# Will this change to a Trainium2 kernel pass its check?

The kernel runs 3 model parts in a row (vith, minicpm2, bitnet) on the 8 cores of one Trainium2 chip. It is written with Tile and Bass and kept as a source tree under src/, which a build step joins into one file. The check builds it, runs it in the instruction-level simulator with the race detector on, and compares the outputs with a reference. The source before the change passes.

## The change

~~~diff
--- a/src/common/stream.py
+++ b/src/common/stream.py
@@ -1,5 +1,5 @@
 from src.common.section import section
-RING = 4
+RING = 6
 class Load:
     def __init__(self, name, src, stage, view=lambda t: t[:], cut=1):
         self.name, self.src, self.stage, self.view, self.cut = name, src, stage, view, cut
@@ -36,11 +36,13 @@
         for _ in range(count):
             with section(self.k, f"load_{self.issued}"):
                 self._issue()
-    def beside(self, count):
+    def beside(self, count, each=1):
         k = self.k
-        for _ in range(count):
+        while count > 0:
             if k.pe.count:
                 k.nc.sync.wait_ge(k.pe.sem, k.pe.count)
-            self._issue()
+            for _ in range(min(each, count)):
+                self._issue()
+            count -= each
             yield
 
--- a/src/schedule.py
+++ b/src/schedule.py
@@ -26,26 +26,26 @@
     weave(k, "warm_start", warm(k, 3, 1, 8))
 def _vith(k, stream):
     k.stage = "v_qkv"
-    weave(k, "v_qkv0", v_qkv.run(k, V0), (stream.beside(6), 0, 1))
-    weave(k, "v_qkv1", v_qkv.run(k, V1), (stream.beside(6), 0, 1))
+    weave(k, "v_qkv0", v_qkv.run(k, V0), (stream.beside(8, 2), 0, 1))
+    weave(k, "v_qkv1", v_qkv.run(k, V1), (stream.beside(9, 2), 0, 1))
     weave(k, "m_tables", m_tables.turn(k))
     weave(k, "b_tables", b_tables.build(k))
     k.stage = "v_attn"
-    weave(k, "v_attn0", v_attention.run(k, V0), (stream.beside(6), 0, 1), (warm(k, 0, 6, 3), 0, 1))
+    weave(k, "v_attn0", v_attention.run(k, V0), (stream.beside(10, 2), 0, 1), (warm(k, 0, 6, 3), 0, 1))
     weave(k, "v_oproj0", v_oproj.run(k, V0))
     v_oproj.share(k, V0)
-    weave(k, "v_attn1", v_attention.run(k, V1), (stream.beside(2), 0, 1), (warm(k, 0, 6, 3), 0, 1))
+    weave(k, "v_attn1", v_attention.run(k, V1), (stream.beside(8, 2), 0, 1), (warm(k, 0, 6, 3), 0, 1))
     weave(k, "v_norm0", v_norms.second(k, V0), (v_oproj.run(k, V1, banks=(0, 1, 3, 4)), 0, 1))
     v_norms.share(k, V0)
     v_oproj.share(k, V1)
     weave(k, "b_keys", b_cache.turns(k, [(lo, min(60, lo + 8), 3 + i % 5, i % 2 == 0) for i, lo in enumerate(range(0, 60, 8))]), (m_mlp.clear(k), 4, 1))
     k.stage = "v_mlp"
-    weave(k, "v_up0", v_mlp.up(k, V0, banks=(0, 1, 3, 4, 5), lag=4), (v_norms.second(k, V1), 1, 1), (stream.beside(6), 0, 1))
+    weave(k, "v_up0", v_mlp.up(k, V0, banks=(0, 1, 3, 4, 5), lag=4), (v_norms.second(k, V1), 1, 1))
     v_norms.share(k, V1)
-    weave(k, "v_down0", v_mlp.down(k, V0), (stream.beside(3), 0, 1))
+    weave(k, "v_down0", v_mlp.down(k, V0))
     v_oproj.share(k, V0)
-    weave(k, "v_up1", v_mlp.up(k, V1), (stream.beside(4), 0, 1))
-    weave(k, "v_down1", v_mlp.down(k, V1, every=5), (_v0_to_m(k), 0, 1), (stream.beside(2), 0, 1))
+    weave(k, "v_up1", v_mlp.up(k, V1))
+    weave(k, "v_down1", v_mlp.down(k, V1, every=5), (_v0_to_m(k), 2, 1))
     m_norms.share(k, A)
     m_norms.share(k, B)
     v_oproj.share(k, V1)
@@ -59,26 +59,26 @@
 def _minicpm2(k, stream):
     k.stage = "m_ab"
     weave(k, "m_qkva", warm(k, 3, 1, 8), (m_qkv.run(k, A), 0, 1), (m_norms.keep_input(k, A), 0, 1))
-    weave(k, "m_attna", m_attention.run(k, A), (m_qkv.run(k, B), 0, 1), (stream.beside(5), 0, 1))
+    weave(k, "m_attna", m_attention.run(k, A), (m_qkv.run(k, B), 0, 1), (stream.beside(8, 2), 0, 1), (v_output.turn(k, V0, (2, 2)), 0, 1))
+    v_output.store(k, V0)
     weave(k, "m_oproja", m_oproj.run(k, A))
     m_oproj.share(k, A)
-    weave(k, "m_firstc", _v1_to_m(k), (stream.beside(2), 0, 1), (m_norms.keep_input(k, B), 3, 1))
+    weave(k, "m_firstc", _v1_to_m(k), (m_norms.keep_input(k, B), 3, 1))
     m_norms.share(k, C)
     weave(k, "m_attnb0", m_attention.run(k, B, (0,)), (warm(k, 0, 4, 2), 0, 1))
     weave(k, "m_norm2a", m_norms.second(k, A), (m_norms.keep_input(k, C), 2, 1))
     m_norms.share(k, A)
-    weave(k, "m_attnb1", m_attention.run(k, B, (1,)), (v_output.turn(k, V0, (1, 2)), 0, 1), (warm(k, 0, 4, 3), 0, 1))
-    v_output.store(k, V0)
-    weave(k, "m_gatea", m_mlp.gate_up(k, A, every=12, lag=1), (m_attention.run(k, B, (2,)), 0, 1), (stream.beside(6), 0, 1))
+    weave(k, "m_attnb1", m_attention.run(k, B, (1,)), (v_output.turn(k, V1, (1, 2)), 0, 1), (warm(k, 0, 4, 3), 0, 1))
+    v_output.store(k, V1)
+    weave(k, "m_gatea", m_mlp.gate_up(k, A, every=12, lag=1), (m_attention.run(k, B, (2,)), 0, 1), (stream.beside(5), 0, 1))
     weave(k, "m_downa", m_mlp.down(k, A))
     m_oproj.share(k, A)
     weave(k, "m_oprojb", m_oproj.run(k, B, banks=(0, 1, 3, 4)))
     m_oproj.share(k, B)
-    weave(k, "m_qkvc", m_qkv.run(k, C), (v_output.turn(k, V1, (6, 7)), 0, 1))
+    weave(k, "m_qkvc", m_qkv.run(k, C))
     k.stage = "m_c"
     weave(k, "b_first", _a_to_bitnet(k))
     b_norms.share(k)
-    v_output.store(k, V1)
     weave(k, "m_attnc0", m_attention.run(k, C, (0,)), (m_output.turn(k, A, (1, 2)), 0, 1), (warm(k, 0, 4, 3), 0, 1))
 def _a_to_bitnet(k):
     yield from m_output.finish(k, A)
@@ -110,19 +110,19 @@
     b_norms.share(k)
     m_oproj.share(k, B)
     weave(k, "m_gatec0", m_mlp.gate_up(k, C, 0, 2, every=12), (stream.beside(4), 0, 1))
-    weave(k, "b_gate", b_mlp.gate(k), (stream.beside(4), 0, 1))
-    weave(k, "b_up", b_mlp.up(k), (m_output.finish(k, B), 1, 1))
+    weave(k, "m_finb", m_output.finish(k, B))
+    weave(k, "b_gate", b_mlp.gate(k), (m_output.turn(k, B, (6, 7)), 1, 1), (stream.beside(4), 0, 1))
+    m_output.store(k, B)
+    weave(k, "b_up", b_mlp.up(k))
     b_mlp.share(k)
     v_output.to_dram(k)
-    m_output.to_dram(k, A)
+    m_output.to_dram(k, A, B)
     k.stage = "tail"
-    weave(k, "m_gatec1", m_mlp.gate_up(k, C, 2, 4, every=12), (m_output.turn(k, B, (6, 7)), 0, 1))
+    weave(k, "m_gatec1", m_mlp.gate_up(k, C, 2, 4, every=12))
     weave(k, "b_down", b_down.run(k))
     b_down.store(k)
     weave(k, "m_downc", m_mlp.down(k, C, banks=(0, 1, 3, 4)))
     m_oproj.share(k, C)
-    m_output.store(k, B)
-    m_output.to_dram(k, B)
     weave(k, "m_finc", m_output.finish(k, C))
     weave(k, "m_rowsc", m_output.turn(k, C, (6, 7)))
     m_output.store_last(k, C)
--- a/src/vith/plan.py
+++ b/src/vith/plan.py
@@ -38,7 +38,7 @@
         (f"v_part{_n}", (128, CORES, TILES * _w), BF16, "v_attn", "v_mlp" if _p is V0 else "m_ab"),
         (f"v_rs{_n}", (128, CORES, TILES * _w), BF16, "start", "v_mlp" if _p is V0 else "m_ab"),
         (f"v_hid{_n}", (128, HID_TILES, _p.count), BF16, "v_mlp", "v_mlp"),
-        (f"v_y{_n}", (128, TILES, _w), BF16, "v_mlp", "m_ab" if _p is V0 else "m_c"),
+        (f"v_y{_n}", (128, TILES, _w), BF16, "v_mlp", "m_ab"),
     ]
 def _rows(name, p=128):
     return lambda k: k.ins[name][:, :].rearrange("(t p) m -> p t m", p=p)
~~~

## Review

The change raises RING from 4 to 6, groups stream issues, and moves output turns and stores. How does src/common/stream.py place, issue and guard its loads, and what does RING control?

~~~text
$ cat -n src/common/stream.py | sed -n '1,60p'
1	from src.common.section import section
2	RING = 4
3	class Load:
4	    def __init__(self, name, src, stage, view=lambda t: t[:], cut=1):
5	        self.name, self.src, self.stage, self.view, self.cut = name, src, stage, view, cut
6	    def pieces(self):
7	        return [(self, i) for i in range(self.cut)]
8	    def operands(self, k, i):
9	        dst, src = self.view(k.sb[self.name]), self.src(k)
10	        if self.cut == 1:
11	            return dst, src
12	        n = dst.shape[1]
13	        lo, hi = i * n // self.cut, (i + 1) * n // self.cut
14	        return dst[:, lo:hi], src[:, lo:hi]
15	class Stream:
16	    def __init__(self, k, loads, stages):
17	        self.k, self.stages = k, stages
18	        self.queue = [piece for load in loads for piece in load.pieces()]
19	        self.issued, self.counts = 0, {}
20	        self.ring = [k.tc.alloc_semaphore(f"load{i}") for i in range(RING)]
21	    def _issue(self):
22	        k, (load, i) = self.k, self.queue.pop(0)
23	        assert self.stages.index(load.stage) <= self.stages.index(k.stage), f"{load.name} is not due in {k.stage}"
24	        if self.counts.get("section") is not k.done:
25	            self.counts = {"section": k.done}
26	        slot = self.issued % RING
27	        sem, before = self.ring[slot], self.counts.get(slot, 0)
28	        if before:
29	            k.nc.sync.wait_ge(sem, before)
30	        dst, src = load.operands(k, i)
31	        k.nc.sync.dma_start(dst, src).then_inc(sem, 16)
32	        self.counts[slot] = before + 16
33	        k.done.setdefault((sem, before + 16), []).append(k.sb[load.name][:])
34	        self.issued += 1
35	    def now(self, count):
36	        for _ in range(count):
37	            with section(self.k, f"load_{self.issued}"):
38	                self._issue()
39	    def beside(self, count):
40	        k = self.k
41	        for _ in range(count):
42	            if k.pe.count:
43	                k.nc.sync.wait_ge(k.pe.sem, k.pe.count)
44	            self._issue()
45	            yield
~~~

Stream._issue (lines 21-34) cycles over RING semaphores, waits for the previous load on the same slot within a section, and asserts at line 23 that the load's stage has been reached. How do src/schedule.py stages, counts of beside and weave order fit together?

~~~text
$ cat -n src/schedule.py | sed -n '1,80p'
1	from src.bitnet import cache as b_cache, down as b_down, mix as b_mix, mlp as b_mlp, norms as b_norms, oproj as b_oproj, qkv as b_qkv, rope as b_rope, scores as b_scores, tables as b_tables
2	from src.common import consts, vectors
3	from src.common.matmul import warm
4	from src.common.parts import A, B, C, V0, V1
5	from src.common.section import weave
6	from src.minicpm2 import attention as m_attention, mlp as m_mlp, norms as m_norms, oproj as m_oproj, output as m_output, qkv as m_qkv, tables as m_tables
7	from src.vith import attention as v_attention, embed, mlp as v_mlp, norms as v_norms, oproj as v_oproj, output as v_output, qkv as v_qkv
8	STAGES = ["start", "v_qkv", "v_attn", "v_mlp", "m_ab", "m_c", "b_attn", "b_oproj", "b_mlp", "tail", "end"]
9	def _start(k, stream):
10	    embed.load(k)
11	    embed.load_vectors(k)
12	    weave(k, "vectors_clear", vectors.clear(k))
13	    consts.build(k)
14	    stream.now(3)
15	    vectors.load(k)
16	    weave(k, "embed", embed.turn(k))
17	    for half in (V0, V1):
18	        weave(k, f"v_first{half.name}", v_norms.first(k, half))
19	        v_norms.share(k, half)
20	    m_tables.load(k, k.nc.sync)
21	    b_tables.load(k, k.nc.sync)
22	    m_tables.build(k)
23	    weave(k, "vectors", vectors.turn(k, 3))
24	    for half in (V0, V1):
25	        weave(k, f"v_bias{half.name}", v_norms.add_bias(k, half, "vith_b_o"))
26	    weave(k, "warm_start", warm(k, 3, 1, 8))
27	def _vith(k, stream):
28	    k.stage = "v_qkv"
29	    weave(k, "v_qkv0", v_qkv.run(k, V0), (stream.beside(6), 0, 1))
30	    weave(k, "v_qkv1", v_qkv.run(k, V1), (stream.beside(6), 0, 1))
31	    weave(k, "m_tables", m_tables.turn(k))
32	    weave(k, "b_tables", b_tables.build(k))
33	    k.stage = "v_attn"
34	    weave(k, "v_attn0", v_attention.run(k, V0), (stream.beside(6), 0, 1), (warm(k, 0, 6, 3), 0, 1))
35	    weave(k, "v_oproj0", v_oproj.run(k, V0))
36	    v_oproj.share(k, V0)
37	    weave(k, "v_attn1", v_attention.run(k, V1), (stream.beside(2), 0, 1), (warm(k, 0, 6, 3), 0, 1))
38	    weave(k, "v_norm0", v_norms.second(k, V0), (v_oproj.run(k, V1, banks=(0, 1, 3, 4)), 0, 1))
39	    v_norms.share(k, V0)
40	    v_oproj.share(k, V1)
41	    weave(k, "b_keys", b_cache.turns(k, [(lo, min(60, lo + 8), 3 + i % 5, i % 2 == 0) for i, lo in enumerate(range(0, 60, 8))]), (m_mlp.clear(k), 4, 1))
42	    k.stage = "v_mlp"
43	    weave(k, "v_up0", v_mlp.up(k, V0, banks=(0, 1, 3, 4, 5), lag=4), (v_norms.second(k, V1), 1, 1), (stream.beside(6), 0, 1))
44	    v_norms.share(k, V1)
45	    weave(k, "v_down0", v_mlp.down(k, V0), (stream.beside(3), 0, 1))
46	    v_oproj.share(k, V0)
47	    weave(k, "v_up1", v_mlp.up(k, V1), (stream.beside(4), 0, 1))
48	    weave(k, "v_down1", v_mlp.down(k, V1, every=5), (_v0_to_m(k), 0, 1), (stream.beside(2), 0, 1))
49	    m_norms.share(k, A)
50	    m_norms.share(k, B)
51	    v_oproj.share(k, V1)
52	def _v0_to_m(k):
53	    yield from v_output.finish(k, V0)
54	    for part in (A, B):
55	        yield from m_norms.first(k, part, k.dve.count)
56	def _v1_to_m(k):
57	    yield from v_output.finish(k, V1)
58	    yield from m_norms.first(k, C, k.dve.count)
59	def _minicpm2(k, stream):
60	    k.stage = "m_ab"
61	    weave(k, "m_qkva", warm(k, 3, 1, 8), (m_qkv.run(k, A), 0, 1), (m_norms.keep_input(k, A), 0, 1))
62	    weave(k, "m_attna", m_attention.run(k, A), (m_qkv.run(k, B), 0, 1), (stream.beside(5), 0, 1))
63	    weave(k, "m_oproja", m_oproj.run(k, A))
64	    m_oproj.share(k, A)
65	    weave(k, "m_firstc", _v1_to_m(k), (stream.beside(2), 0, 1), (m_norms.keep_input(k, B), 3, 1))
66	    m_norms.share(k, C)
67	    weave(k, "m_attnb0", m_attention.run(k, B, (0,)), (warm(k, 0, 4, 2), 0, 1))
68	    weave(k, "m_norm2a", m_norms.second(k, A), (m_norms.keep_input(k, C), 2, 1))
69	    m_norms.share(k, A)
70	    weave(k, "m_attnb1", m_attention.run(k, B, (1,)), (v_output.turn(k, V0, (1, 2)), 0, 1), (warm(k, 0, 4, 3), 0, 1))
71	    v_output.store(k, V0)
72	    weave(k, "m_gatea", m_mlp.gate_up(k, A, every=12, lag=1), (m_attention.run(k, B, (2,)), 0, 1), (stream.beside(6), 0, 1))
73	    weave(k, "m_downa", m_mlp.down(k, A))
74	    m_oproj.share(k, A)
75	    weave(k, "m_oprojb", m_oproj.run(k, B, banks=(0, 1, 3, 4)))
76	    m_oproj.share(k, B)
77	    weave(k, "m_qkvc", m_qkv.run(k, C), (v_output.turn(k, V1, (6, 7)), 0, 1))
78	    k.stage = "m_c"
79	    weave(k, "b_first", _a_to_bitnet(k))
80	    b_norms.share(k)
~~~

Stream takes a list of loads and the stage names from its caller. Where in the whole of src/ are Load, Stream, RING, weave, section and the stage list defined and used?

~~~text
$ grep -rnE 'Load\(|Stream\(|RING|def weave|def section|STAGES|def warm|alloc_semaphore|def (store|turn|finish|to_dram|store_last)\b' src
src/main.py:8:from src.schedule import STAGES, run
src/main.py:15:    arena = Arena(nc, consts.ENTRIES + vectors.ENTRIES + norm.ENTRIES + vith.ENTRIES + minicpm2.ENTRIES + bitnet.ENTRIES, STAGES)
src/main.py:20:        run(k, Stream(k, vith.LOADS + bitnet.KEYS + minicpm2.LOADS + bitnet.LOADS, STAGES))
src/minicpm2/output.py:5:def finish(k, part):
src/minicpm2/output.py:8:def turn(k, part, banks):
src/minicpm2/output.py:10:def store(k, part):
src/minicpm2/output.py:12:def to_dram(k, *parts):
src/minicpm2/output.py:15:def store_last(k, part):
src/minicpm2/tables.py:17:def turn(k):
src/minicpm2/plan.py:63:    Load("m_wqkv", _tiles("minicpm2_w_q", cols=slice(0, 128)), "v_qkv", _part(0, 128)),
src/minicpm2/plan.py:64:    Load("m_wqkv", _tiles("minicpm2_w_k"), "v_qkv", _part(128, 192)),
src/minicpm2/plan.py:65:    Load("m_wqkv", _tiles("minicpm2_w_q", cols=slice(128, 192)), "v_qkv", _part(192, 256)),
src/minicpm2/plan.py:66:    Load("m_wqkv", _tiles("minicpm2_w_v"), "v_qkv", _part(256, 320)),
src/minicpm2/plan.py:67:    Load("m_wo01", lambda k: k.ins["minicpm2_w_o"][0:128, :], "v_attn"),
src/minicpm2/plan.py:68:    Load("m_wo2", lambda k: k.ins["minicpm2_w_o"][128:192, :], "v_attn", lambda t: t[0:64, :]),
src/minicpm2/plan.py:69:    Load("m_wgate", _tiles("minicpm2_w_gate"), "v_attn", cut=4),
src/minicpm2/plan.py:70:    Load("m_wup", _tiles("minicpm2_w_up"), "v_attn", cut=4),
src/minicpm2/plan.py:71:    Load("m_wdown", lambda k: k.ins["minicpm2_w_down"][0:384, :].rearrange("(t p) m -> p t m", p=128), "v_attn", lambda t: t[:, 0:3, :], cut=3),
src/minicpm2/plan.py:72:    Load("m_wdown", lambda k: k.ins["minicpm2_w_down"][384:480, :], "v_attn", lambda t: t[32:128, 3, :]),
src/schedule.py:8:STAGES = ["start", "v_qkv", "v_attn", "v_mlp", "m_ab", "m_c", "b_attn", "b_oproj", "b_mlp", "tail", "end"]
src/common/section.py:5:        self.sem, self.count = tc.alloc_semaphore(name), 0
src/common/section.py:24:def section(k, name):
src/common/section.py:33:def weave(k, name, main, *others):
src/common/stream.py:2:RING = 4
src/common/stream.py:20:        self.ring = [k.tc.alloc_semaphore(f"load{i}") for i in range(RING)]
src/common/stream.py:26:        slot = self.issued % RING
src/common/rows.py:2:def turn(k, out, y, banks):
src/common/vectors.py:19:    rows, sp, landed = k.sb["vec_rows"], k.nc.sync, k.tc.alloc_semaphore("vectors")
src/common/vectors.py:29:def turn(k, bank):
src/common/attention.py:4:RING = 3
src/common/attention.py:27:        if u - RING in turned:
src/common/attention.py:28:            wait(act, k.pe, turned[u - RING])
src/common/attention.py:29:        p = p_ring[0 : unit.rows, u % RING, 0 : unit.keys]
src/common/attention.py:31:    def turn(u):
src/common/attention.py:33:        p = p_ring[0 : unit.rows, u % RING, :]
src/common/attention.py:44:    def store(u):
src/common/matmul.py:25:def warm(k, bank, steps, count):
src/common/kernel.py:14:    def finish(self, **used):
src/vith/output.py:6:def finish(k, part):
src/vith/output.py:9:def turn(k, part, banks):
(60 lines in all)
~~~

The listing put the LOADS of minicpm2 at src/minicpm2/plan.py lines 63-72 and weave at src/common/section.py line 33. How do section and weave end and hand memory over to Tile?

~~~text
$ cat -n src/common/section.py | sed -n '1,75p'
1	from contextlib import contextmanager
2	SETS = 3
3	class Line:
4	    def __init__(self, tc, name):
5	        self.sem, self.count = tc.alloc_semaphore(name), 0
6	    def mark(self, inst):
7	        inst.then_inc(self.sem, 1)
8	        self.count += 1
9	        return self.count
10	def wait(engine, line, count):
11	    if count:
12	        engine.wait_ge(line.sem, count)
13	class Lines:
14	    def __init__(self, tc):
15	        self.sets = [{n: Line(tc, f"{n}{i}") for n in ("pe", "act", "dve", "pool")} for i in range(SETS)]
16	        self.turn = 0
17	    def next(self):
18	        self.turn += 1
19	        lines = self.sets[self.turn % SETS]
20	        for line in lines.values():
21	            line.count = 0
22	        return lines
23	@contextmanager
24	def section(k, name):
25	    lines = k.lines.next()
26	    k.pe, k.act, k.dve, k.pool = (lines[n] for n in ("pe", "act", "dve", "pool"))
27	    k.done = {}
28	    with k.tc.tile_critical(name=name, done=k.done):
29	        yield
30	        for line in lines.values():
31	            if line.count:
32	                k.done.setdefault((line.sem, line.count), [])
33	def weave(k, name, main, *others):
34	    with section(k, name):
35	        for i, _ in enumerate(main):
36	            for stage, first, every in others:
37	                if i >= first and (i - first) % every == 0:
38	                    next(stage, None)
39	        for stage, _, _ in others:
40	            for _ in stage:
41	                pass
~~~

The change's last hunk is in src/vith/plan.py, where v_y of V1 now ends in m_ab instead of m_c. What entries and LOADS does the whole of that file hold?

~~~text
$ cat -n src/vith/plan.py | sed -n '1,80p'
1	from src.common.hw import BF16, CORES, F32, MESH, OWN, TOKENS
2	from src.common.parts import HALVES, V0
3	from src.common.stream import Load
4	from src.vith.config import DIM, HEADS, HIDDEN, HID_TILES, MINE, TILES, WIDTH
5	SHARDS = {
6	    **{f"vith_w_{n}": (None, MESH) for n in ("q", "k", "v", "up")},
7	    **{f"vith_b_{n}": (MESH,) for n in ("q", "k", "v", "up")},
8	    "vith_w_o": (MESH, None),
9	    "vith_w_down": (MESH, None),
10	}
11	ENTRIES = [
12	    ("v_wq", (128, TILES, MINE), BF16, "start", "v_qkv"),
13	    ("v_wk", (128, TILES, MINE), BF16, "start", "v_qkv"),
14	    ("v_wv", (128, TILES, MINE), BF16, "start", "v_qkv"),
15	    ("v_wo", (DIM, HEADS, WIDTH), BF16, "start", "v_attn"),
16	    ("v_wup", (128, TILES, HIDDEN), BF16, "start", "v_mlp"),
17	    ("v_wdown", (128, HID_TILES, WIDTH), BF16, "start", "v_mlp"),
18	    ("v_ga", (128, TILES), BF16, "start", "start"),
19	    ("v_ba", (128, TILES), BF16, "start", "start"),
20	    ("v_xtok", (OWN, WIDTH), BF16, "start", "start"),
21	    ("v_xperm", (128, TILES, OWN), BF16, "start", "start"),
22	    ("v_q", (DIM, HEADS, TOKENS), BF16, "v_qkv", "v_attn"),
23	    ("v_k", (DIM, HEADS, TOKENS), BF16, "v_qkv", "v_attn"),
24	    ("v_vt", (DIM, HEADS, TOKENS), BF16, "v_qkv", "v_qkv"),
25	    ("v_v", (128, 4, MINE), BF16, "v_qkv", "v_attn"),
26	    ("v_p", (128, 3, TOKENS), BF16, "v_attn", "v_attn"),
27	    ("v_stat", (128, 8, 4), F32, "v_attn", "v_attn"),
28	]
29	for _p in HALVES:
30	    _n, _w = _p.name, _p.width
31	    ENTRIES += [
32	        (f"v_x{_n}", (128, TILES, _w), F32, "start", "m_ab"),
33	        (f"v_h{_n}", (128, TILES, _w), BF16, "start", "v_mlp"),
34	        (f"v_x16{_n}", (128, TILES, _w), BF16, "v_attn", "v_mlp"),
35	        (f"v_hall{_n}", (128, CORES, TILES * _w), BF16, "start", "v_mlp"),
36	        (f"v_pt{_n}", (128, HEADS, 4, _p.count), BF16, "v_attn", "v_attn"),
37	        (f"v_mix{_n}", (DIM, HEADS, _p.count), BF16, "v_attn", "v_attn"),
38	        (f"v_part{_n}", (128, CORES, TILES * _w), BF16, "v_attn", "v_mlp" if _p is V0 else "m_ab"),
39	        (f"v_rs{_n}", (128, CORES, TILES * _w), BF16, "start", "v_mlp" if _p is V0 else "m_ab"),
40	        (f"v_hid{_n}", (128, HID_TILES, _p.count), BF16, "v_mlp", "v_mlp"),
41	        (f"v_y{_n}", (128, TILES, _w), BF16, "v_mlp", "m_ab" if _p is V0 else "m_c"),
42	    ]
43	def _rows(name, p=128):
44	    return lambda k: k.ins[name][:, :].rearrange("(t p) m -> p t m", p=p)
45	def _perm(name):
46	    return lambda k: k.ins[name][:, :].rearrange("(p t) m -> p t m", t=TILES)
47	LOADS = [
48	    Load("v_wv", _perm("vith_w_v"), "start"),
49	    Load("v_wq", _perm("vith_w_q"), "start"),
50	    Load("v_wk", _perm("vith_w_k"), "start"),
51	    Load("v_wo", _rows("vith_w_o", DIM), "start"),
52	    Load("v_wup", _rows("vith_w_up"), "start", cut=5),
53	    Load("v_wdown", _rows("vith_w_down"), "start", cut=5),
54	]
~~~

The listing put finish and turn of the vith outputs in src/vith/output.py. What do they run?

~~~text
$ cat -n src/vith/output.py | sed -n '1,40p'
1	from src.common import exchange, norm, residual, rows
2	from src.common.parts import A, B, C, V0
3	from src.vith.config import WIDTH
4	def _rows(k, part):
5	    return k.sb[f"rows{part.name}"][:, 0:WIDTH]
6	def finish(k, part):
7	    n = part.name
8	    yield from residual.add(k, k.sb[f"v_x{n}"][:], k.sb[f"v_rs{n}"][:], norm.BANK, copy16=k.sb[f"v_y{n}"][:], keep=False)
9	def turn(k, part, banks):
10	    yield from rows.turn(k, _rows(k, part), k.sb[f"v_y{part.name}"][:], banks)
11	def store(k, part):
12	    exchange.rows_everywhere(k, k.dram["v_out"][:, :], _rows(k, part), (A, B) if part is V0 else (C,))
13	def to_dram(k):
14	    k.nc.sync.dma_start(k.outs[0][:, :], k.dram["v_out"][:, :], cond=k.is_rank0)
~~~

The change passes banks (2, 2) to v_output.turn for V0, which src/vith/output.py line 10 forwards to rows.turn. How does src/common/rows.py use its banks, and what protects a bank that is used twice?

~~~text
$ cat -n src/common/rows.py | sed -n '1,40p'
1	from src.common.section import wait
2	def turn(k, out, y, banks):
3	    nc, tiles, n = k.nc, y.shape[1], y.shape[2]
4	    for i, (b, lo) in enumerate(zip(banks, range(0, tiles, 8))):
5	        w = min(8, tiles - lo)
6	        ps = k.bank16(b, n, w * 128)
7	        for t in range(w):
8	            tr = nc.tensor.transpose(ps[:, t * 128 : (t + 1) * 128], y[:, lo + t, :], k.sb["ident"][:])
9	        v = k.pe.mark(tr)
10	        name, line, engine, copy = ("act", k.act, nc.scalar, nc.scalar.copy) if i % 2 == 0 else ("dve", k.dve, nc.vector, nc.vector.tensor_copy)
11	        wait(engine, k.pe, v)
12	        line.mark(copy(out[:, lo * 128 : (lo + w) * 128], ps))
13	        k.finish(pe=["ident", b, *k.named(y)], **{name: [b, *k.named(out)]})
14	        yield
~~~

rows.turn (lines 4-14) never waits for the copy out of a bank before the next transpose, so banks (2, 2) expose bank 2 whenever v_y has more than 8 tiles. m_attna weaves m_attention.run of A beside the moved turn. Which PSUM banks, engines and waits does src/common/attention.py use for scores, transposes and mixes?

~~~text
$ cat -n src/common/attention.py | sed -n '1,75p'
1	from src.common.hw import ALU, FN, X
2	from src.common.section import wait
3	S_BANKS, T_BANKS = (3, 4, 5), (6, 7)
4	RING = 3
5	def banks(units):
6	    return (*S_BANKS[: len(units)], *T_BANKS[: len(units)])
7	class Unit:
8	    def __init__(self, rows, keys, score, starts, store):
9	        self.rows, self.keys, self.score, self.starts, self.store = rows, keys, score, starts, store
10	def run(k, units, p_ring, stat, mixes, by_act):
11	    pe, dve, act = k.nc.tensor, k.nc.vector, k.nc.scalar
12	    n = len(units)
13	    scored, peaked, exped, normed, turned, stored = ({} for _ in range(6))
14	    free = {}
15	    ident = k.sb["ident"]
16	    def score(u):
17	        unit = units[u]
18	        if u - 3 in exped:
19	            wait(pe, k.act, exped[u - 3])
20	        scored[u] = k.pe.mark(unit.score(k.bank(S_BANKS[u % 3], unit.rows, unit.keys)))
21	    def peak(u):
22	        unit, st = units[u], stat[0 : units[u].rows, u, :]
23	        ps = k.bank(S_BANKS[u % 3], unit.rows, unit.keys)
24	        wait(dve, k.pe, scored[u])
25	        peaked[u] = k.dve.mark(dve.reduce_max(st[:, 0:1], ps, axis=X, negate=True))
26	        wait(act, k.dve, peaked[u])
27	        if u - RING in turned:
28	            wait(act, k.pe, turned[u - RING])
29	        p = p_ring[0 : unit.rows, u % RING, 0 : unit.keys]
30	        exped[u] = k.act.mark(act.activation(p, ps, FN.Exp, bias=st[:, 0:1], accum_out=st[:, 1:2]))
31	    def turn(u):
32	        unit, st = units[u], stat[0 : units[u].rows, u, :]
33	        p = p_ring[0 : unit.rows, u % RING, :]
34	        wait(dve, k.act, exped[u])
35	        wait(dve, k.dve, k.dve.mark(dve.reciprocal(st[:, 2:3], st[:, 1:2])))
36	        normed[u] = k.dve.mark(dve.tensor_scalar(p[:, 0 : unit.keys], p[:, 0 : unit.keys], st[:, 2:3], None, op0=ALU.mult))
37	        if u % 2 in free:
38	            wait(pe, *free[u % 2])
39	        wait(pe, k.dve, normed[u])
40	        ps = k.bank16(T_BANKS[u % 2], 128, len(unit.starts) * unit.rows)
41	        for c, at in enumerate(unit.starts):
42	            tr = pe.transpose(ps[:, c * unit.rows : (c + 1) * unit.rows], p[:, at : at + 128], ident[0 : unit.rows, 0 : unit.rows])
43	        turned[u] = k.pe.mark(tr)
44	    def store(u):
45	        unit = units[u]
46	        src = k.bank16(T_BANKS[u % 2], 128, len(unit.starts) * unit.rows).rearrange("p (c n) -> p c n", n=unit.rows)
47	        line, engine, copy = (k.act, act, act.copy) if by_act(u) else (k.dve, dve, dve.tensor_copy)
48	        wait(engine, k.pe, turned[u])
49	        stored[u] = free[u % 2] = (line, line.mark(copy(unit.store, src)))
50	    def mix(u):
51	        for v in range(max(0, u - 1), u + 1):
52	            wait(pe, *stored[v])
53	        free[u % 2] = mixes[u](T_BANKS[u % 2])
54	    score(0)
55	    for step in range(n + 2):
56	        if step + 1 < n:
57	            score(step + 1)
58	        if step < n:
59	            peak(step)
60	        yield
61	        if 0 <= step - 1 < n:
62	            turn(step - 1)
63	        if 0 <= step - 2 < n:
64	            store(step - 2)
65	            if step - 2 in mixes:
66	                mix(step - 2)
~~~

m_qkv.run of B is woven into m_attna together with the moved turn. Which banks and waits does src/minicpm2/qkv.py use?

~~~text
$ cat -n src/minicpm2/qkv.py | sed -n '1,75p'
1	from src.common.hw import ALU
2	from src.common.section import wait
3	from src.minicpm2.config import DIM, PART_TILES, TILES, TILE_SIZES, TILE_STARTS
4	OUT = ("m_q01", "m_kq")
5	def _product(k, part, bank, rows, lo):
6	    h = k.sb[f"m_hall{part.name}"][:].rearrange("p r (t n) -> p r t n", n=part.width)
7	    ps = k.bank(bank, rows, part.count)
8	    for t in range(TILES):
9	        mm = k.nc.tensor.matmul(ps, lhsT=k.sb["m_wqkv"][:, t, lo : lo + rows], rhs=h[:, :, t, :], start=t == 0, stop=t == TILES - 1)
10	    return ps, k.pe.mark(mm)
11	def _first_term(k, part, i, ps, v):
12	    nc, sb, n = k.nc, k.sb, part.count
13	    wait(nc.scalar, k.pe, v)
14	    raw = k.act.mark(nc.scalar.copy(sb["m_raw"][:, i, 0:n], ps))
15	    wait(nc.vector, k.act, raw)
16	    t1 = k.dve.mark(nc.vector.scalar_tensor_tensor(sb["m_t1"][:, i, 0:n], ps, sb["m_scale"][:, i : i + 1], sb["m_cos"][:, part.cols], op0=ALU.mult, op1=ALU.mult))
17	    return raw, t1
18	def _cross_term(k, part, i, bank, raw):
19	    nc, sb, n = k.nc, k.sb, part.count
20	    ps = k.bank(bank, 128, n)
21	    wait(nc.tensor, k.act, raw)
22	    v = k.pe.mark(nc.tensor.matmul(ps, lhsT=sb["m_turn"][:], rhs=sb["m_raw"][:, i, 0:n], start=True, stop=True))
23	    wait(nc.vector, k.pe, v)
24	    v = k.dve.mark(nc.vector.scalar_tensor_tensor(sb["m_t2"][:, i, 0:n], ps, sb["m_scale"][:, i : i + 1], sb["m_sin"][:, part.cols], op0=ALU.mult, op1=ALU.mult))
25	    wait(nc.vector, k.dve, v)
26	    return k.dve.mark(nc.vector.tensor_tensor(sb[OUT[i]][:, part.cols], sb["m_t1"][:, i, 0:n], sb["m_t2"][:, i, 0:n], op=ALU.add))
27	def _turn_values(k, part, bank, copied):
28	    nc, sb = k.nc, k.sb
29	    tiles = PART_TILES[part.name]
30	    rows = TILE_SIZES[tiles[0]]
31	    ps = k.bank16(bank, rows, len(tiles) * DIM)
32	    wait(nc.tensor, k.act, copied)
33	    for i, c in enumerate(tiles):
34	        tr = nc.tensor.transpose(ps[:, i * DIM : (i + 1) * DIM], sb["m_vt"][:, TILE_STARTS[c] : TILE_STARTS[c] + rows], sb["ident"][0:DIM, 0:DIM])
35	    wait(nc.vector, k.pe, k.pe.mark(tr))
36	    k.dve.mark(nc.vector.tensor_copy(sb["m_v"][0:rows, tiles[0] : tiles[-1] + 1, :], ps.rearrange("p (c d) -> p c d", d=DIM)))
37	def run(k, part):
38	    nc, sb = k.nc, k.sb
39	    ps1, v = _product(k, part, 0, 128, 128)
40	    raw1, cos1 = _first_term(k, part, 1, ps1, v)
41	    yield
42	    ps0, v = _product(k, part, 1, 128, 0)
43	    raw0, cos0 = _first_term(k, part, 0, ps0, v)
44	    yield
45	    wait(nc.tensor, k.dve, cos1)
46	    turned1 = _cross_term(k, part, 1, 0, raw1)
47	    wait(nc.tensor, k.dve, cos0)
48	    psv, v = _product(k, part, 1, DIM, 256)
49	    wait(nc.scalar, k.pe, v)
50	    copied = k.act.mark(nc.scalar.copy(sb["m_vt"][:, part.cols], psv))
51	    yield
52	    wait(nc.tensor, k.dve, turned1)
53	    turned0 = _cross_term(k, part, 0, 0, raw0)
54	    wait(nc.tensor, k.act, copied)
55	    ps = k.bank(1, 128, part.count)
56	    v = k.pe.mark(nc.tensor.matmul(ps, lhsT=sb["swap"][0:64, :], rhs=sb["m_kq"][0:64, part.cols], start=True, stop=True))
57	    wait(nc.scalar, k.pe, v)
58	    k.act.mark(nc.scalar.copy(sb["m_k2"][64:128, part.cols], ps[64:128, :]))
59	    yield
60	    wait(nc.tensor, k.dve, turned0)
61	    _turn_values(k, part, 0, copied)
62	    k.finish(
63	        pe=[0, 1, f"m_hall{part.name}", "m_wqkv", "m_turn", "m_raw", "m_kq", "m_vt", "swap", "ident"],
64	        act=[0, 1, "m_raw", "m_vt", "m_k2"],
65	        dve=[0, 1, "m_t1", "m_t2", "m_q01", "m_kq", "m_v", "m_cos", "m_sin", "m_scale"],
66	    )
67	    yield
~~~

Further hazards: stream counts against stages, semaphore supply for RING 6, arena space for v_y1. Stream uses the queue of vith.LOADS, bitnet.KEYS, minicpm2.LOADS and bitnet.LOADS in that order. The stage stamps in src/bitnet/plan.py, together with the stage reached when each load is issued, decide whether the later loads still meet the assertion in Stream._issue. Which stages and cuts do KEYS and LOADS have there?

~~~text
$ grep -rnE 'cut=|LOADS|Load\(' src/bitnet/plan.py
56:KEYS = [Load("b_kraw", _pairs("bitnet_k_past"), "v_qkv", cut=6)]
57:LOADS = [
58:    Load("b_wqkv", _tiles("bitnet_w_q"), "m_ab", _part(0, Q_COLS), cut=5),
59:    Load("b_wqkv", _tiles("bitnet_w_k"), "m_ab", _part(Q_COLS, KV_END)),
60:    Load("b_wqkv", _tiles("bitnet_w_v"), "m_ab", _part(KV_END, QKV)),
61:    Load("b_v", _pairs("bitnet_v_past"), "m_ab", cut=6),
62:    Load("b_wo", _tiles("bitnet_w_o"), "b_attn", cut=5),
63:    Load("b_wgate", _tiles("bitnet_w_gate"), "b_oproj", cut=5),
64:    Load("b_wup", _tiles("bitnet_w_up"), "b_oproj", cut=5),
65:    Load("b_wdown", _tiles("bitnet_w_down", HID), "b_mlp", cut=8),
~~~

rows.turn steps through tiles in groups of 8, so the number of tiles in src/vith/config.py decides whether bank 2 is used twice. How many tiles does vith have, more than 8 or not?

~~~text
$ cat -n src/vith/config.py | sed -n '1,20p'
1	NAME = "vith"
2	WIDTH = 1280
3	TILES = WIDTH // 128
4	HEADS = 2
5	DIM = 80
6	MINE = HEADS * DIM
7	HIDDEN = 640
8	HID_TILES = HIDDEN // 128
9	SCALE = 0.111803399
10	EPS = 1e-06
~~~

src/common/section.py line 28 puts each weave inside tc.tile_critical with a done table. Does the library text say that Tile adds waits between instructions inside such a region, which would close the bank 2 hazard?

~~~text
$ grep -rnE tile_critical docs
(library or docs, not printed)
~~~

docs/trainium-docs/programming-models/02-tile.md line 118 says that Tile puts no waits of its own between the instructions in the body of a critical section, and vith has 1280 // 128 = 10 tiles, so bank 2 is written twice. Does the detector report the two unordered uses of bank 2 in m_attna as a data race?

## Verdict

1. The change moves v_output.turn(V0) into m_attna with banks (2, 2); before, (1, 2) gave each group its own bank.
2. src/vith/config.py lines 2-3 give 10 tiles, so rows.py line 4 makes two groups, both in bank 2. Lines 8-13 order the Scalar copy after the transposes, but no line makes the second transposes wait for that copy. Distinct banks were the guard.
3. Weave order: Scalar issues exped[0] (1), raw1 (2), the copy (3). Before the second transposes, score(2) waits in the kernel's code only where u - 3 is in exped (attention.py lines 18-19), and the second _product has no wait in its code. Tile puts no waits between the instructions in the body of a tile_critical section. The hazard fires: PE writes bank 2 while Scalar may read it.
4. Stream: 3+8+9=20 loads are the 14 vith and 6 key pieces; 10+8=18 are the minicpm2 pieces, due by v_attn; 8+5=13 are b_wqkv and b_v, due in m_ab. The assertion holds.
5. v_y1 is last read in m_attnb1, stage m_ab, so its shorter life holds.
6. Open, weighed lower: semaphore supply, the arena's new placement.

Forecast: data race.

## The check

~~~text
tile_stack_vith_minicpm2_bitnet.py: 50 modules, 1680 lines
E   concourse.bass_interp.WorkerRaceCondition: Worker process crashed during simulation: 3 (exit code 1), 4 (exit code 1), 5 (exit code 1), 6 (exit code 1), 8 (exit code 1)
E   Worker 3 raised bass_rust.PsumBankConflict: PSUM bank conflict (core 2): PE WRITE(bank2) and the earlier Activation READ(bank2) both use PSUM bank 2, partitions 0-31, and nothing orders them: the earlier instruction is Activation instruction #75 and engine PE is only synchronized with Activation instructions through #72. Two engines may not access one 2048-byte PSUM bank within the same 32-partition quadrant at the same time, reads included and whether or not their bytes overlap (here partitions 0-31 on Activation and 0-31 on PE): the bank is one single-ported RAM per partition and the hardware does not arbitrate. On trn2 the NEFF runs to completion and NRT reports TRAINIUM_NC_ERROR_TYPE_PSUM_COLLISION (NRT_EXEC_COMPLETED_WITH_ERR, code 1004), a colliding read can return corrupted data and a colliding Activation or DVE write is mostly dropped; measured for every pairing of a PE write, an Activation read or write and a DVE read or write in one block, clean across quadrants and across banks. Order the two with a semaphore wait, or put them on different banks. (neuron-cc's scheduler
E   Prior Instruction I-1794 : ACT TensorCopy wait:S[pe2]>=28 out=[dt.bfloat16@timed_kernel/rows0_181_set:[[1536, 32], [1, 1024]]] in=[dt.bfloat16@bank2_set:[[1024, 32], [1, 1024]]]  update:S[act2]++1 layer=timed_kernel
E   Current Instruction I-1820 :  PE Matmult out=[dt.bfloat16@bank2_set:[[1024, 32], [1, 128]]] in=[dt.bfloat16@timed_kernel/ident_94_set:[[128, 128], [1, 128]], dt.bfloat16@timed_kernel/v_y0_147_set+256:[[320, 128], [1, 32]]] start_tensor_calc=True stop_tensor_calc=True is_transpose=True tile_size=(128, 32) tile_position=(0, 0)  layer=timed_kernel
E   Prior READ AP: PhysicalAccessPattern(ap=[[1024, 32], [1, 1024]], offset=0, dtype=dt.bfloat16, dynamic_ap_info=None, memref='bank2', memsetref='bank2_set', shape_register=None, bass_ap=None)
E   Current WRITE AP: PhysicalAccessPattern(ap=[[1024, 32], [1, 128]], offset=0, dtype=dt.bfloat16, dynamic_ap_info=None, memref='bank2', memsetref='bank2_set', shape_register=None, bass_ap=None)
E   Prior Instruction Traceback:
E     File "test_sim_stack_vith_minicpm2_bitnet.py", line 1161, in test_tile_stack_vith_minicpm2_bitnet
E       _rtest()
E     File "test_sim_stack_vith_minicpm2_bitnet.py", line 867, in test_tile_stack_vith_minicpm2_bitnet
E       _ret = tile_stack_vith_minicpm2_bitnet_kernel(tc, ins, outs)
E     File "src/main.py:20, in tile_stack_vith_minicpm2_bitnet_kernel
E       schedule__run(k, common_stream__Stream(k, vith_plan__LOADS + bitnet_plan__KEYS + minicpm2_plan__LOADS + bitnet_plan__LOADS, schedule__STAGES))
E     File "src/schedule.py:133, in schedule__run
E       schedule___minicpm2(k, stream)
E     File "src/schedule.py:62, in schedule___minicpm2
E       common_section__weave(k, "m_attna", minicpm2_attention__run(k, common_parts__A), (minicpm2_qkv__run(k, common_parts__B), 0, 1), (stream.beside(8, 2), 0, 1), (vith_output__turn(k, common_parts__V0, (2, 2)), 0, 1))
E     File "src/common/section.py:38, in common_section__weave
E       next(stage, None)
E     File "src/vith/output.py:10, in vith_output__turn
E       yield from common_rows__turn(k, vith_output___rows(k, part), k.sb[f"v_y{part.name}"][:], banks)
E     File "src/common/rows.py:12, in common_rows__turn
E       line.mark(copy(out[:, lo * 128 : (lo + w) * 128], ps))
E   Current Instruction Traceback:
E     File "test_sim_stack_vith_minicpm2_bitnet.py", line 1161, in test_tile_stack_vith_minicpm2_bitnet
E       _rtest()
E     File "test_sim_stack_vith_minicpm2_bitnet.py", line 867, in test_tile_stack_vith_minicpm2_bitnet
E       _ret = tile_stack_vith_minicpm2_bitnet_kernel(tc, ins, outs)
E     File "src/main.py:20, in tile_stack_vith_minicpm2_bitnet_kernel
E       schedule__run(k, common_stream__Stream(k, vith_plan__LOADS + bitnet_plan__KEYS + minicpm2_plan__LOADS + bitnet_plan__LOADS, schedule__STAGES))
E     File "src/schedule.py:133, in schedule__run
E       schedule___minicpm2(k, stream)
E     File "src/schedule.py:62, in schedule___minicpm2
E       common_section__weave(k, "m_attna", minicpm2_attention__run(k, common_parts__A), (minicpm2_qkv__run(k, common_parts__B), 0, 1), (stream.beside(8, 2), 0, 1), (vith_output__turn(k, common_parts__V0, (2, 2)), 0, 1))
E     File "src/common/section.py:38, in common_section__weave
E       next(stage, None)
E     File "src/vith/output.py:10, in vith_output__turn
E       yield from common_rows__turn(k, vith_output___rows(k, part), k.sb[f"v_y{part.name}"][:], banks)
E     File "src/common/rows.py:8, in common_rows__turn
E       tr = nc.tensor.transpose(ps[:, t * 128 : (t + 1) * 128], y[:, lo + t, :], k.sb["ident"][:])
E   (The other workers' errors are in this exception's `raised`, and on stderr.)
1 failed
~~~

## Finding the cause

Worker 3, core 2, reports a PsumBankConflict on bank 2 between the Scalar copy of rows.py line 12 and the transposes of line 8 in m_attna. Banks 0 and 1 belong to m_qkv there and 3 to 7 to attention, so the turn has bank 2 alone. Does a wait on the previous copy in rows.turn let the kernel pass?

The message names PE WRITE(bank2) against the earlier Activation READ(bank2), with PE synchronized only through Activation instruction #72 while the copy is #75. src/schedule.py line 62 of the change gives v_output.turn(V0) banks (2, 2). With 10 tiles, src/common/rows.py line 4 makes two groups; the first is copied by Scalar (line 12, pe2 >= 28), and the transposes of the second (line 8) enter bank 2 without a wait on that copy. turn(0), with its wait for normed[0] (src/common/attention.py line 39), runs only after the yield of step 1, at which the second transposes are issued. Before the change the banks (1, 2) differed, so no wait was needed. The new pair (2, 2) set it off.

~~~diff
--- a/src/common/rows.py
+++ b/src/common/rows.py
@@ -1,15 +1,18 @@
 from src.common.section import wait
 def turn(k, out, y, banks):
     nc, tiles, n = k.nc, y.shape[1], y.shape[2]
+    free = {}
     for i, (b, lo) in enumerate(zip(banks, range(0, tiles, 8))):
         w = min(8, tiles - lo)
         ps = k.bank16(b, n, w * 128)
+        if b in free:
+            wait(nc.tensor, *free[b])
         for t in range(w):
             tr = nc.tensor.transpose(ps[:, t * 128 : (t + 1) * 128], y[:, lo + t, :], k.sb["ident"][:])
         v = k.pe.mark(tr)
         name, line, engine, copy = ("act", k.act, nc.scalar, nc.scalar.copy) if i % 2 == 0 else ("dve", k.dve, nc.vector, nc.vector.tensor_copy)
         wait(engine, k.pe, v)
-        line.mark(copy(out[:, lo * 128 : (lo + w) * 128], ps))
+        free[b] = (line, line.mark(copy(out[:, lo * 128 : (lo + w) * 128], ps)))
         k.finish(pe=["ident", b, *k.named(y)], **{name: [b, *k.named(out)]})
         yield
 
~~~

The second group of transposes waits for the Scalar copy out of bank 2, so the bank conflict should go. Turns with two different banks gain no wait. No cycle follows, since that copy waits only for earlier transposes. The kernel likely passes.

~~~text
tile_stack_vith_minicpm2_bitnet.py: 50 modules, 1683 lines
Relative error of output 0 in the simulator: 3.357e-03
Relative error of output 1 in the simulator: 3.805e-03
Relative error of output 2 in the simulator: 6.495e-03
1 passed
~~~

The fix was run again with one part left out at a time (lines of the changed kernel):
- src/common/rows.py:4: needed; without it: E   NameError: name 'free' is not defined
- src/common/rows.py:7: needed; without it: E   concourse.bass_interp.WorkerRaceCondition: Worker process crashed during simulation: 1 (exit code 1), 2 (exit code 1), 3 (exit code 1), 4 (exit code 1), 6 (exit code 1), 7 (exit code 1), 8 (exit c
- src/common/rows.py:12: needed; without it: E   concourse.bass_interp.WorkerRaceCondition: Worker process crashed during simulation: 1 (exit code 1), 2 (exit code 1), 3 (exit code 1), 4 (exit code 1), 5 (exit code 1), 6 (exit code 1), 7 (exit c

## Why

The change calls v_output.turn for V0 with banks (2, 2) in section m_attna. v_y0 has ten tiles, so the loop in src/common/rows.py makes two groups, both in PSUM bank 2. Scalar copies the first group into rows0, and the second group's transposes followed on PE without a wait for that copy. The run reported PsumBankConflict: PE was only synchronized with Activation instructions through #72, while the copy was #75. With a PE wait on the copy's count where a bank recurs, the kernel passed; leaving out that wait brought back a WorkerRaceCondition, whose printed line ends before naming a bank.

In these runs, rows.turn held without a wait between its two groups where their banks differed, failed where both used bank 2, and held there once PE waited for the first copy.

Read before the verdict: src/common/stream.py:1-60, src/schedule.py:1-80, src/common/section.py:1-75, src/vith/plan.py:1-80, src/vith/output.py:1-40, src/common/rows.py:1-40, src/common/attention.py:1-75, src/minicpm2/qkv.py:1-75, src/vith/config.py:1-20.
